# Will this change to a Trainium2 kernel pass its check?

The kernel runs 3 model parts in a row (unet, mamba780, pythia1b) on the 8 cores of one Trainium2 chip. It is written with Tile and Bass and kept as a source tree under src/, which a build step joins into one file. The check builds it, runs it in the instruction-level simulator with the race detector on, and compares the outputs with a reference. The source before the change passes.

## The change

~~~diff
--- a/src/schedule.py
+++ b/src/schedule.py
@@ -1,3 +1,4 @@
+from concourse import mybir
 from src.common import arena, stream
 from src.common.exchange import GAIN, PIECES, arrival, on_rank0_wait, sends_done
 from src.common.kernel import BF
@@ -143,7 +144,7 @@
 def pythia_layer(k):
     b = k.ps
     k.sp.wait_ge(k.sem("mo.xp"), 1)
-    k.sp.wait_ge(k.sem("mg.r24"), 64)
+    k.sp.wait_ge(k.sem("mg.l"), 16 * 5)
     stream.issue(k, pythia.L_PO, pythia.out(k) + pythia.down(k, 1))
     m_output.sum24(k, b[6])
     rows.partial_send(k, 0)
@@ -218,8 +219,9 @@
         pythia_layer(k)
         last_rows(k, y1)
         k.sp.wait_ge(*stream.loaded(k, pythia.L_DN1))
-    store(k, k.outs[0], y0)
-    for j, i in enumerate(rows.BLOCKS):
-        store(k, k.outs[1][128 * i : 128 * i + 128], y1[j])
-    k.nc.sync.dma_start(out=k.outs[2], in_=k.sb["y2row"][:])
+    with k.tc.manual_schedule(engines={mybir.EngineType.SP}):
+        store(k, k.outs[0], y0)
+        for j, i in enumerate(rows.BLOCKS):
+            store(k, k.outs[1][128 * i : 128 * i + 128], y1[j])
+        k.nc.sync.dma_start(out=k.outs[2], in_=k.sb["y2row"][:])
 
~~~

## Review

The diff alters one wait in pythia_layer. What do lines 81 to 160 of src/schedule.py place before and after that wait on the engine that waits?

~~~text
$ cat -n src/schedule.py | sed -n '81,160p'
81	    m_conv.taps(k, 0)
82	    decay.fades(k, 3, b[0])
83	    m_conv.taps(k, 1)
84	    decay.fades(k, 4, b[7])
85	    proj.gate(k, b[6], 2, "mn.dv", 2)
86	    gate.copy_z(k, 2, b[6])
87	    k.pool.wait_ge(k.sem("mj.pe"), 6)
88	    rows.residual(k)
89	    output.send_rows(k, y0)
90	    stream.issue_by(k.pool, k.sem("w.qkv"), pythia.attention(k, "kv"))
91	    rows.repeat(k)
92	    for x in (2, 3, 4):
93	        m_conv.taps(k, x)
94	    load_table(k, SILU)
95	    for x in range(5):
96	        m_conv.activate(k, x)
97	    ssd.link(k, b[7])
98	    proj.gate(k, b[6], 1, "mg.z", 1)
99	    gate.copy_z(k, 1, b[6])
100	    ssd.turn(k)
101	    ssd.values(k)
102	    k.pe.wait_ge(k.sem("mf.ac"), 16)
103	    proj.gate(k, b[6], 0, "mg.z", 2)
104	    gate.copy_z(k, 0, b[6])
105	    gate.silu(k, 2)
106	    k.pe.wait_ge(k.sem("mf.ac"), 18)
107	    ssd.states(k, b[7], b[0])
108	    for c in (1, 0):
109	        gate.silu(k, c)
110	    ssd.inside(k, 2, b[4])
111	    rows.spread(k, 0, b[1])
112	    rows.spread(k, 1, b[2])
113	    ssd.carried(k, 2, b[7])
114	    gate.gate(k, 2, b[4])
115	    ssd.inside(k, 1, b[5])
116	    ssd.carried_pe(k, 1, b[0])
117	    ssd.inside(k, 0, b[3])
118	    rows.spread(k, 2, b[1], (k.sem("mr.rx"), 1))
119	    gate.turn(k, 2, b[6])
120	    ssd.carried_dve(k, 1, b[0])
121	    m_output.partial24(k, b[7])
122	    k.pe.wait_ge(k.sem("mg.t"), 2)
123	    k.pe.wait_ge(k.sem("ms.dv"), 13)
124	    m_output.residual_rows(k, b[4], b[6])
125	    gate.gate(k, 1, b[5])
126	    rows.partial_pe(k, 0, b[7], (k.sem("mo.p24"), 1))
127	    rows.partial_pe(k, 1, b[5], (k.sem("mg.dv"), 2))
128	    p_prep.gains(k)
129	    rows.copy(k, 0, b[7])
130	    rows.copy(k, 1, b[5])
131	    m_output.residual_turn(k, b[0])
132	    gate.turn(k, 1, b[1])
133	    gate.gate(k, 0, b[3])
134	    rows.partial_pe(k, 2, b[4], (k.sem("mo.x"), 3))
135	    gate.turn(k, 0, b[2])
136	    rows.copy(k, 2, b[4])
137	    rows.squares_send(k)
138	    rows.partial_pe(k, 3, b[0], (k.sem("mo.x"), 4))
139	    rows.copy(k, 3, b[0])
140	    load_table(k, SQRT)
141	    rows.partial_pe(k, 4, b[3], (k.sem("mg.out"), 3))
142	    rows.copy(k, 4, b[3])
143	def pythia_layer(k):
144	    b = k.ps
145	    k.sp.wait_ge(k.sem("mo.xp"), 1)
146	    k.sp.wait_ge(k.sem("mg.r24"), 64)
147	    stream.issue(k, pythia.L_PO, pythia.out(k) + pythia.down(k, 1))
148	    m_output.sum24(k, b[6])
149	    rows.partial_send(k, 0)
150	    rows.partial_pe(k, 5, b[1], (k.sem("mg.t"), 3))
151	    rows.copy(k, 5, b[1])
152	    rows.partial_send(k, 1)
153	    p_norm.mean(k, b[6][:, 312:336])
154	    rows.partial_pe(k, 6, b[2], (k.sem("mg.t"), 4))
155	    rows.copy(k, 6, b[2])
156	    rows.squares_scale(k)
157	    p_norm.variance(k, b[6][:, 336:360])
158	    load_table(k, EXP)
159	    rows.partial_pe(k, 7, b[7], rows.copied(k, 0))
160	    rows.partial_pe(k, 8, b[5], rows.copied(k, 1))
~~~

The diff replaces a wait on mg.r24 by one on mg.l. Which lines in src increment, clear or wait on either semaphore?

~~~text
$ grep -rnE 'mg\.|"mg|r24|mo\.xp' src
src/mamba/output.py:12:    turn(k, [(dst, s["yT"][:, ch, 384 - LAST : 384]) for ch, dst in enumerate(rows)]).then_inc(k.sem("mo.xp"), 1)
src/mamba/output.py:14:    a.wait_ge(k.sem("mo.xp"), 1)
src/mamba/output.py:24:    turn(k, zip(columns(turned, 12, LAST), columns(x[:], 12))).then_inc(k.sem("mo.xp"), 1)
src/mamba/output.py:25:    a.wait_ge(k.sem("mo.xp"), 2)
src/mamba/output.py:30:    pe.wait_ge(k.sem("mg.t"), 1)
src/mamba/output.py:38:    here, sent = k.sem("mg.r24"), k.sem("mg.l")
src/mamba/output.py:39:    p.wait_ge(k.sem("mg.sq"), 1)
src/mamba/output.py:43:        to_all(k, s["r24"][:, :, 512 * n : 512 * n + 512], s["p24"][32 * n : 32 * n + LAST, :], "R (h a) c -> S (R a) h c", here, sent, h=2)
src/mamba/output.py:47:    pe.wait_ge(k.sem("mg.r24"), 64)
src/mamba/output.py:50:            mm = pe.matmul(bank[:, LAST * ch : LAST * ch + LAST], s["r24"][:, h, 128 * ch : 128 * ch + 128], s["pick"][0:96, 32 + 24 * h : 56 + 24 * h],
src/mamba/output.py:53:    v.wait_ge(k.sem("mg.r24"), 64)
src/mamba/rows.py:10:    deal(k, s["rx"][:, :, 0:1280], s["xt"][:, 0:3], "R (S a) i c -> S a i (R c)", k.sem("mr.x"), k.sem("mg.l"))
src/mamba/rows.py:26:    k.pool.wait_ge(k.sem("mg.sq"), 3)
src/mamba/rows.py:28:        deal(k, k.sb["ssr"][32 * n : 32 * n + ROWS], k.sb["ssq"][:], "R (S a) i -> S a R i", k.sem("mr.s"), k.sem("mg.l"))
src/mamba/rows.py:41:    for wait in ((k.sem("mg.t"), 2 + x // 3), *waits):
src/mamba/rows.py:53:    k.pool.wait_ge(k.sem("mg.r24"), 64)
src/mamba/gate.py:7:    k.act.activation(k.sb["sz"][:, c], bank[:, 0:MINE], ACT.Identity, scale=k.sb["rst"][:, c : c + 1]).then_inc(k.sem("mg.z"), 1)
src/mamba/gate.py:9:    k.act.wait_ge(k.sem("mg.z"), 3 - c)
src/mamba/gate.py:10:    k.act.activation(k.sb["sz"][:, c], k.sb["sz"][:, c], ACT.Silu).then_inc(k.sem("mg.ac"), 1)
src/mamba/gate.py:14:    v.wait_ge(k.sem("mg.ac"), 3 - c)
src/mamba/gate.py:18:        v.tensor_tensor(s["ysum"][:, c - 1], y, s["ysum"][:, c - 1], ALU.add).then_inc(k.sem("mg.dv"), 1)
src/mamba/gate.py:19:        v.wait_ge(k.sem("mg.dv"), 3 - c)
src/mamba/gate.py:21:    v.tensor_tensor(s["mg"][:, c], y, s["sz"][:, c], ALU.mult).then_inc(k.sem("mg.out"), 1)
src/mamba/gate.py:22:    a.wait_ge(k.sem("mg.out"), 3 - c)
src/mamba/gate.py:24:        a.wait_ge(k.sem("mg.sq"), 2 - c)
src/mamba/gate.py:25:    a.activation(s["sqj"][:], s["mg"][:, c], ACT.Square, accum_out=s["ssq"][:, c : c + 1]).then_inc(k.sem("mg.sq"), 1)
src/mamba/gate.py:29:    pe.wait_ge(k.sem("mg.out"), n)
src/mamba/gate.py:30:    turn_blocks(k, zip(columns(b, 3), columns(s["mg"][:, c], 3))).then_inc(k.sem("mg.pe"), 1)
src/mamba/gate.py:31:    v.wait_ge(k.sem("mg.pe"), n)
src/mamba/gate.py:35:        v.tensor_tensor(s["gT24"][:, :, 0:24], src[:, :, 104:128], gain.to_broadcast([128, 3, 24]), ALU.mult).then_inc(k.sem("mg.t"), 1)
src/mamba/gate.py:36:    v.tensor_tensor(s["gT"][:, :, 128 * c : 128 * c + 128], src, gain.to_broadcast([128, 3, 128]), ALU.mult).then_inc(k.sem("mg.t"), 1)
src/mamba/plan.py:11:PLAN += pack("UG", 0, [("rx", (ROWS, 3, CH), BF), ("r24", (96, 2, CH), BF), ("link", (P, 384), BF), ("put2", (P, 2, 128), BF), ("pb", (P, 2, CH), BF),
src/mamba/plan.py:22:PLAN += pack("MA", 0, [("sz", (P, 3, MINE), BF), ("mg", (P, 3, MINE), BF), ("gT", (P, 3, 384), BF), ("sqj", (P, MINE), BF)])
src/pythia/output.py:34:    deal(k, s["rv"][:], s["po"][:].rearrange("p c t -> p (c t)"), "R p (S f) -> S p R f", k.sem("po.r"), k.sem("mg.l"))
src/pythia/output.py:49:    to_all(k, s["y2row"][:], s["y2s"][:], "R p c -> S p (R c)", k.sem("po.y"), k.sem("mg.l"))
src/schedule.py:98:    proj.gate(k, b[6], 1, "mg.z", 1)
src/schedule.py:103:    proj.gate(k, b[6], 0, "mg.z", 2)
src/schedule.py:122:    k.pe.wait_ge(k.sem("mg.t"), 2)
src/schedule.py:127:    rows.partial_pe(k, 1, b[5], (k.sem("mg.dv"), 2))
src/schedule.py:141:    rows.partial_pe(k, 4, b[3], (k.sem("mg.out"), 3))
(45 lines in all)
~~~

The grep listed src/mamba/output.py lines 38-53 among the lines that handle mg.r24 and mg.l, and lines in rows.py and src/pythia/output.py that also pass mg.l. What does each semaphore count in output.py?

~~~text
$ cat -n src/mamba/output.py | sed -n '1,62p'
1	from src.common.exchange import to_all
2	from src.common.kernel import ALU, AXIS, BF
3	from src.common.roots import by_act
4	from src.common.stream import RING, TURN, ring
5	from src.common.turn import columns, turn
6	from src.mamba.config import EPS, INNER, LAST
7	from src.mamba.plan import L_O
8	def residual_rows(k, bank_a, bank_b):
9	    s, a = k.sb, k.act
10	    wide, fold, x = bank_a[:].bitcast(BF), bank_b[:].bitcast(BF), s["xrow"]
11	    rows = columns(wide[0:LAST], 8) + columns(fold[0:LAST], 2)
12	    turn(k, [(dst, s["yT"][:, ch, 384 - LAST : 384]) for ch, dst in enumerate(rows)]).then_inc(k.sem("mo.xp"), 1)
13	    by = x[:, 0:1280].rearrange("p (r q) -> p r q", q=160)
14	    a.wait_ge(k.sem("mo.xp"), 1)
15	    a.copy(by[:, :, 0:128], wide[0:LAST, 0:1024].rearrange("p (r q) -> p r q", q=128))
16	    for h in range(2):
17	        a.copy(by[:, :, 128 + h : 160 : 2], fold[0:LAST, 128 * h : 128 * h + 128].rearrange("p (r c) -> p r c", r=8)).then_inc(k.sem("mo.x"), 1)
18	    a.wait_ge(k.sem("mo.x"), 2)
19	    a.copy(x[:, 1280:1536], x[:, 0:256]).then_inc(k.sem("mo.x"), 1)
20	def residual_turn(k, bank):
21	    s, pe, a, x = k.sb, k.pe, k.act, k.sb["xrow"]
22	    turned = bank[:].bitcast(BF)[:, 0 : 12 * LAST]
23	    pe.wait_ge(k.sem("mo.x"), 3)
24	    turn(k, zip(columns(turned, 12, LAST), columns(x[:], 12))).then_inc(k.sem("mo.xp"), 1)
25	    a.wait_ge(k.sem("mo.xp"), 2)
26	    a.copy(s["xres"][:].rearrange("p c t -> p (c t)"), turned).then_inc(k.sem("mo.x"), 1)
27	def partial24(k, bank):
28	    s, pe, a, p = k.sb, k.pe, k.act, k.pool
29	    pe.wait_ge(ring(k, L_O), TURN * (L_O // RING + 1))
30	    pe.wait_ge(k.sem("mg.t"), 1)
31	    for m in range(3):
32	        for n in range(3):
33	            mm = pe.matmul(bank[32 * n : 32 * n + 32, :], s["gT24"][:, m], s["wor"][:, m, 512 * n : 512 * n + 512], start=(m == 0), stop=(m == 2),
34	                           tile_position=(0, 32 * n))
35	    mm.then_inc(k.sem("mo.pe24"), 1)
36	    a.wait_ge(k.sem("mo.pe24"), 1)
37	    a.copy(s["p24"][:], bank[0:96, :]).then_inc(k.sem("mo.p24"), 1)
38	    here, sent = k.sem("mg.r24"), k.sem("mg.l")
39	    p.wait_ge(k.sem("mg.sq"), 1)
40	    to_all(k, s["ssg24"][:].unsqueeze(2), s["ssq"][128 - LAST : 128, 2:3], "R p i -> S p R i", here, sent)
41	    p.wait_ge(k.sem("mo.p24"), 1)
42	    for n in range(3):
43	        to_all(k, s["r24"][:, :, 512 * n : 512 * n + 512], s["p24"][32 * n : 32 * n + LAST, :], "R (h a) c -> S (R a) h c", here, sent, h=2)
44	def sum24(k, bank):
45	    s, pe, v, dv = k.sb, k.pe, k.dve, k.sem("mo.dv24")
46	    bank_s = bank[:, 12 * LAST : 13 * LAST]
47	    pe.wait_ge(k.sem("mg.r24"), 64)
48	    for ch in range(12):
49	        for h in range(2):
50	            mm = pe.matmul(bank[:, LAST * ch : LAST * ch + LAST], s["r24"][:, h, 128 * ch : 128 * ch + 128], s["pick"][0:96, 32 + 24 * h : 56 + 24 * h],
51	                           start=(h == 0), stop=(h == 1))
52	    mm.then_inc(k.sem("mo.pe24"), 1)
53	    v.wait_ge(k.sem("mg.r24"), 64)
54	    v.tensor_reduce(s["rs24"][:], s["ssg24"][:], AXIS.X, ALU.add).then_inc(dv, 1)
55	    v.wait_ge(dv, 1)
56	    v.tensor_scalar(s["dgs"][:], s["eye"][0:LAST, 0:LAST], s["rs24"][:], None, ALU.mult).then_inc(dv, 1)
57	    pe.wait_ge(dv, 2)
58	    pe.matmul(bank_s, s["ones_f"][0:LAST, :], s["dgs"][:]).then_inc(k.sem("mo.pe24"), 1)
59	    v.wait_ge(k.sem("mo.pe24"), 3)
60	    v.tensor_scalar(s["rsb"][:], bank_s, 1.0 / INNER, EPS, ALU.mult, ALU.add).then_inc(dv, 1)
61	    by_act(k, s["rsb"][:], dv, 3, k.sem("mo.rs"), 1)
62	    v.wait_ge(dv, 4)
~~~

The grep listed src/mamba/rows.py lines 10 and 28 as passing mg.l. In what order does rows.py issue its transfers on that semaphore and what do they count?

~~~text
$ cat -n src/mamba/rows.py | sed -n '1,75p'
1	from src.common.exchange import deal, to_rank0
2	from src.common.kernel import ALU, AXIS
3	from src.common.roots import by_pool
4	from src.mamba.config import CH, EPS, INNER, ROWS
5	BLOCKS = (2, 1, 0)
6	WHO = "ddadaaaaa"
7	def residual(k):
8	    s, p = k.sb, k.pool
9	    p.wait_ge(k.sem("un.y"), 4)
10	    deal(k, s["rx"][:, :, 0:1280], s["xt"][:, 0:3], "R (S a) i c -> S a i (R c)", k.sem("mr.x"), k.sem("mg.l"))
11	def repeat(k):
12	    k.pool.wait_ge(k.sem("mr.x"), 16)
13	    k.pool.tensor_copy(k.sb["rx"][:, :, 1280:CH], k.sb["rx"][:, :, 0:256]).then_inc(k.sem("mr.dup"), 1)
14	def spread(k, j, bank, *waits):
15	    s, i = k.sb, BLOCKS[j]
16	    for wait in ((k.sem("mr.dup"), 1), *waits):
17	        k.pe.wait_ge(*wait)
18	    for n in range(3):
19	        mm = k.pe.matmul(bank[32 * n : 32 * n + 32, :], s["eye_bf"][0:ROWS, 0:32], s["rx"][:, i, 512 * n : 512 * n + 512], tile_position=(0, 32 * n))
20	    mm.then_inc(k.sem("mr.sp"), 1)
21	    k.act.wait_ge(k.sem("mr.sp"), j + 1)
22	    k.act.copy(s["rxs"][:, i], bank[0:96, :]).then_inc(k.sem("mr.rx"), 1)
23	def squares_begin(k):
24	    k.pool.memset(k.sb["ssr"][:], 1.0)
25	def squares_send(k):
26	    k.pool.wait_ge(k.sem("mg.sq"), 3)
27	    for n in range(3):
28	        deal(k, k.sb["ssr"][32 * n : 32 * n + ROWS], k.sb["ssq"][:], "R (S a) i -> S a R i", k.sem("mr.s"), k.sem("mg.l"))
29	def squares_scale(k):
30	    v, dv, rs = k.dve, k.sem("mr.dv"), k.sb["rs"][:]
31	    v.wait_ge(k.sem("mr.s"), 48)
32	    v.tensor_reduce(rs, k.sb["ssr"][:].rearrange("p r i -> p i r"), AXIS.X, ALU.add).then_inc(dv, 1)
33	    v.wait_ge(dv, 1)
34	    v.tensor_scalar(rs, rs, 1.0 / INNER, EPS, ALU.mult, ALU.add).then_inc(dv, 1)
35	    k.pool.wait_ge(dv, 2)
36	    by_pool(k, rs).then_inc(k.sem("mr.pool"), 1)
37	def copied(k, x):
38	    return k.sem(f"mr.e{WHO[x]}"), WHO[: x + 1].count(WHO[x])
39	def partial_pe(k, x, bank, *waits):
40	    s, pe, i, n = k.sb, k.pe, BLOCKS[x // 3], x % 3
41	    for wait in ((k.sem("mg.t"), 2 + x // 3), *waits):
42	        pe.wait_ge(*wait)
43	    for m in range(3):
44	        mm = pe.matmul(bank[:], s["gT"][:, m, 128 * i : 128 * i + 128], s["wor"][:, m, 512 * n : 512 * n + 512], start=(m == 0), stop=(m == 2))
45	    mm.then_inc(k.sem("mr.pe"), 1)
46	def copy(k, x, bank):
47	    j, n = x // 3, x % 3
48	    eng = {"a": k.act, "d": k.dve}[WHO[x]]
49	    dst = (k.sb["pb"][:, j] if j < 2 else k.sb["pb2"][:])[:, 512 * n : 512 * n + 512]
50	    eng.wait_ge(k.sem("mr.pe"), x + 1)
51	    (eng.copy if WHO[x] == "a" else eng.tensor_copy)(dst, bank[:]).then_inc(copied(k, x)[0], 1)
52	def partial_send(k, j):
53	    k.pool.wait_ge(k.sem("mg.r24"), 64)
54	    for x in range(3 * j, 3 * j + 3):
55	        k.pool.wait_ge(*copied(k, x))
56	    deal(k, k.sb["rb"][:, BLOCKS[j]], k.sb["pb"][:, j] if j < 2 else k.sb["pb2"][:], "R (S a) c -> S (R a) c", k.sem(f"mr.r{j}"), k.sem("mr.l"))
57	def finish(k, j, bank, *waits):
58	    s, pe, v, i = k.sb, k.pe, k.dve, BLOCKS[j]
59	    for wait in ((k.sem(f"mr.r{j}"), 16), *waits):
60	        pe.wait_ge(*wait)
61	    for n in range(3):
62	        mm = pe.matmul(bank[32 * n : 32 * n + 32, :], s["pick"][:, 0:32], s["rb"][:, i, 512 * n : 512 * n + 512], tile_position=(0, 32 * n))
63	    mm.then_inc(k.sem("mr.fin"), 1)
64	    for wait in ((k.sem("mr.fin"), j + 1), (k.sem("mr.pool"), 1), (k.sem("mr.rx"), 3)):
65	        v.wait_ge(*wait)
66	    v.scalar_tensor_tensor(s["yb"][0:96, i], bank[0:96, :], s["rs"][:, i : i + 1], s["rxs"][:, i], ALU.mult, ALU.add).then_inc(k.sem("mr.y"), 1)
67	def send(k, dram, j):
68	    out = dram.rearrange("(s a) c -> s a c", s=8)
69	    def moves(r):
70	        return [(out[r, :, 512 * n : 512 * n + 512], k.sb["yb"][32 * n : 32 * n + ROWS, BLOCKS[j]]) for n in range(3)]
71	    k.pool.wait_ge(k.sem("mr.y"), j + 1)
72	    k.act.wait_ge(k.sem("mr.y"), j + 1)
73	    for dst, src in moves(0):
74	        k.act.dma_start(out=dst, in_=src).then_inc(k.sem(f"mo.own{j}"), 16)
75	    to_rank0(k, moves, f"mo.rows{j}")
~~~

schedule.py line 147 issues pythia.out and pythia.down(k, 1) after the wait that was changed. Which tiles do these loads write and where does the Pythia plan place them?

~~~text
$ cat -n src/pythia/plan.py | sed -n '1,75p'
1	from src.common.arena import pack
2	from src.common.kernel import BF, F32, P
3	from src.mamba.plan import L_KP, LOADS as MAMBA_LOADS
4	from src.pythia.config import CHUNKS, HEAD, NROWS, OWN, TOK, UP
5	PLAN = pack("PK", 0, [("kT", (P, 2, TOK, 128), BF), ("pwq", (P, CHUNKS, HEAD), BF), ("pwk", (P, CHUNKS, HEAD), BF), ("pwv", (P, CHUNKS, HEAD), BF),
6	                      ("vp", (P, TOK, HEAD), BF)])
7	PLAN += pack("MA", 0, [("kp", (P, TOK, HEAD), BF)])
8	PLAN += pack("UW", 0, [("wup", (P, CHUNKS, 128 * UP), BF)])
9	PLAN += [("wdown", (P, UP, 2048), BF, "MW", 0), ("pwo", (P, 2, 2048), BF, "MW", 32768)]
10	PLAN += pack("SPARE", 3584, [("prow", (NROWS, 128), BF), ("pcol", (P, NROWS), F32), ("rot", (64, 64), BF)])
11	PLAN += pack("UA", 1280, [("y2row", (TOK, 2048), BF)])
12	PLAN += pack("UA", 6400, [
13	    ("xT", (P, CHUNKS, TOK), BF), ("ha", (P, CHUNKS, TOK), BF), ("hm", (P, CHUNKS, TOK), BF), ("pgain", (P, 4, CHUNKS, TOK), BF), ("pt1", (P, CHUNKS, TOK), BF),
14	    ("xf", (P, OWN, TOK), F32), ("xsq", (P, OWN, TOK), BF), ("xh", (P, OWN, TOK), BF), ("rsb", (P, TOK), F32), ("lnm", (P, TOK), F32), ("lnr", (P, TOK), F32),
15	    ("dgs", (TOK, TOK), F32), ("qk", (P, 2, 2, TOK), BF), ("vT", (P, 2, TOK), F32), ("prod", (P, 2, TOK), F32), ("sS", (P, TOK), F32),
16	    ("pe1", (TOK, 130), BF), ("pT", (P, TOK), BF), ("dg2", (TOK, 2, TOK), F32), ("rp", (P, 2, TOK), F32), ("mixT", (P, 2, TOK), BF),
17	    ("upb", (P, UP, TOK), F32), ("hid", (P, UP, TOK), BF), ("eye8", (P, 128), BF)])
18	PLAN += pack("MA", 0, [("rv", (P, 8, 2 * TOK), F32), ("po", (P, CHUNKS, TOK), F32), ("ysl", (P, 2, TOK), F32),
19	                          ("y2s", (TOK, HEAD), BF), ("smx", (TOK, 4), F32)])
20	L_VP, L_UP0, L_UP1, L_DN0, L_PO, L_DN1 = range(MAMBA_LOADS, MAMBA_LOADS + 6)
21	def _thirds(dst, src, cuts):
22	    return [(dst[:, a:b], src[:, a:b]) for a, b in zip(cuts, cuts[1:])]
23	def _rows(x):
24	    return x.rearrange("(k p) n -> p k n", p=128)
25	def early(k):
26	    past = k.ins["pythia1b_k_past"].rearrange("b o s e -> s (b o) e")
27	    return [_thirds(k.sb["kp"], past, (0, 8, 16, 24))]
28	def attention(k, names):
29	    return [(k.sb[f"pw{x}"][:], _rows(k.ins[f"pythia1b_w_{x}"])) for x in names]
30	def values(k):
31	    return [_thirds(k.sb["vp"], k.ins["pythia1b_v_past"].rearrange("b o s e -> s (b o) e"), (0, 8, 16, 24))]
32	def up(k, half):
33	    cuts = (0, 3, 6, 8) if half == 0 else (8, 11, 14, 16)
34	    return [_thirds(k.sb["wup"], _rows(k.ins["pythia1b_w_up"]), cuts)]
35	def down(k, half):
36	    cuts = (0, 2, 3, 4) if half == 0 else (4, 6, 7, 8)
37	    return [_thirds(k.sb["wdown"], _rows(k.ins["pythia1b_w_down"]), cuts)]
38	def out(k):
39	    o, w = _rows(k.ins["pythia1b_w_o"]), k.sb["pwo"]
40	    return [[(w[:, 0], o[:, 0]), (w[:, 1, 0:1024], o[:, 1, 0:1024]), (w[:, 1, 1024:2048], o[:, 1, 1024:2048])]]
~~~

The Pythia plan imports pack from src.common.arena and puts pwo at MW 32768. How does src/common/arena.py place tiles?

~~~text
$ cat -n src/common/arena.py | sed -n '1,80p'
1	from contextlib import contextmanager
2	from src.common.kernel import BF, F32, P
3	BASE, END = 16640, 229344
4	SIZES = dict(CONST=8192, UW=33280, UG=23040, UA=19968, MO=9216, PK=49152, MA=27648, MW=29696, YT=7680, SPARE=4832)
5	START, _at = {}, BASE
6	for _name, _size in SIZES.items():
7	    START[_name] = _at
8	    _at += _size
9	assert _at <= END and not any(x % 256 for x in START.values()), START
10	def pack(region, byte, tensors):
11	    rows = []
12	    for name, shape, dtype in tensors:
13	        size = 2 if dtype == BF else 4
14	        for n in shape[1:]:
15	            size *= n
16	        rows.append((name, shape, dtype, region, byte))
17	        byte += (size + 31) // 32 * 32
18	    assert byte <= SIZES[region], (region, name, byte)
19	    return rows
20	def place(k, plan):
21	    for name, shape, dtype, region, byte in plan:
22	        k.sb[name] = k.nc.alloc_sbuf_tensor_at(name, list(shape), dtype, offset=START[region] + byte)
23	def banks(k):
24	    for i in range(8):
25	        k.ps[i] = k.nc.alloc_psum_tensor(f"bank{i}", [P, 512], F32)
26	@contextmanager
27	def section(k, name, ready=(), engines=("pe", "act", "dve", "pool", "sp")):
28	    k.sb.touched, k.ps.touched, done = frozenset(), frozenset(), {}
29	    with k.tc.tile_critical(name=name, done=done):
30	        yield
31	        tiles = [t[:] for t in (*(k.sb[n] for n in sorted(k.sb.touched)), *(k.ps[i] for i in sorted(k.ps.touched)))]
32	        for e in engines:
33	            fin = k.sem(f"{name}.{e}")
34	            getattr(k, e).nop().then_inc(fin, 1)
35	            done[(fin, 1)] = tiles
36	        for sem, tensors in ready:
37	            done[(k.sem(sem), 1)] = [t[:] for t in tensors]
~~~

The Pythia plan puts pwo at MW 32768 with 8192 bytes, past the 29696 bytes of MW. What does src place in YT, SPARE and MW, which those bytes may overlap?

~~~text
$ grep -rnE '"(YT|SPARE|MW)"' src
src/mamba/plan.py:8:PLAN += pack("MW", 0, [("wub", (P, KC, WIDTH), BF), ("wz", (P, KC, MINE), BF), ("wdt", (P, KC, HEADS), BF)])
src/pythia/plan.py:9:PLAN += [("wdown", (P, UP, 2048), BF, "MW", 0), ("pwo", (P, 2, 2048), BF, "MW", 32768)]
src/pythia/plan.py:10:PLAN += pack("SPARE", 3584, [("prow", (NROWS, 128), BF), ("pcol", (P, NROWS), F32), ("rot", (64, 64), BF)])
src/unet/plan.py:55:    ("yT", (P, CHUNKS, 384), BF, "YT", 0),
~~~

residual_rows reads yT before mo.xp rises. Which other lines of src read or write yT, wub, wz, wdt, pwo or wdown, whose bytes may be shared?

~~~text
$ grep -rnE 'yT|wub|"wz"|wdt|pwo|wdown|mj\.pe' src
src/mamba/proj.py:5:    y, w = k.sb["yT"], k.sb["wub"]
src/mamba/proj.py:8:        (bank, lambda ch, at=at: w[:, ch, at : at + 128], lambda ch, a, b: y[:, ch, a:b], k.sem("mj.pe")) for bank, at in zip(banks, (U, BC, BC + 128))])
src/mamba/proj.py:10:    y, w = k.sb["yT"], k.sb["wdt"]
src/mamba/proj.py:14:        whole(k, bank[:, 6 * i : 6 * i + 6], lambda ch: y[:, ch, 128 * i : 128 * i + 128], lambda ch: w[:, ch], k.sem("mj.pe"))
src/mamba/proj.py:16:    whole(k, bank[:, 0:384], lambda ch: k.sb["wub"][:, ch, U + at : U + at + 128], lambda ch: k.sb["yT"][:, ch], k.sem("mj.pe"))
src/mamba/proj.py:18:    y, w = k.sb["yT"], k.sb["wz"]
src/mamba/proj.py:20:    whole(k, bank[:, 0:MINE], lambda ch: y[:, ch, 128 * i : 128 * i + 128], lambda ch: w[:, ch], k.sem("mj.pe"))
src/mamba/norm.py:8:    y, sq = k.sb["yT"], k.sb["sq"]
src/mamba/output.py:12:    turn(k, [(dst, s["yT"][:, ch, 384 - LAST : 384]) for ch, dst in enumerate(rows)]).then_inc(k.sem("mo.xp"), 1)
src/mamba/decay.py:8:    v.wait_ge(k.sem("mj.pe"), 6)
src/mamba/gate.py:5:    k.act.wait_ge(k.sem("mj.pe"), 11 - c)
src/mamba/plan.py:8:PLAN += pack("MW", 0, [("wub", (P, KC, WIDTH), BF), ("wz", (P, KC, MINE), BF), ("wdt", (P, KC, HEADS), BF)])
src/mamba/plan.py:42:    wub, w = k.sb["wub"], {x: k.ins[f"mamba780_w_{x}"] for x in "zu"}
src/mamba/plan.py:45:    for dst, src in ((wub[:, :, U:BC], mine), (wub[:, :, BC:WIDTH], w["u"][:, 3072:3328]), (k.sb["wz"], w["z"])):
src/mamba/plan.py:49:    dst, src = k.sb["wdt"], k.ins["mamba780_w_dt"]
src/mamba/conv.py:12:    v.wait_ge(k.sem("mj.pe"), READY[x])
src/mamba/prep.py:62:    for n, name in enumerate(("wub", "wz", "wdt")):
src/mamba/prep.py:64:        if name == "wdt":
src/mamba/prep.py:69:        v.wait_ge(done, 14 * n + (1 if name == "wdt" else 10))
src/pythia/output.py:20:            pe.matmul(bank[:, TOK * o : TOK * o + TOK], s["pwo"][:, m, 128 * o : 128 * o + 128], s["mixT"][:, m], start=False, stop=False, skip_group_check=True)
src/pythia/output.py:26:            mm = pe.matmul(bank[:, TOK * o : TOK * o + TOK], s["wdown"][:, j, 128 * o : 128 * o + 128], s["hid"][:, j], start=False,
src/pythia/plan.py:9:PLAN += [("wdown", (P, UP, 2048), BF, "MW", 0), ("pwo", (P, 2, 2048), BF, "MW", 32768)]
src/pythia/plan.py:37:    return [_thirds(k.sb["wdown"], _rows(k.ins["pythia1b_w_down"]), cuts)]
src/pythia/plan.py:39:    o, w = _rows(k.ins["pythia1b_w_o"]), k.sb["pwo"]
src/schedule.py:60:    k.sp.wait_ge(k.sem("mj.pe"), 8)
src/schedule.py:87:    k.pool.wait_ge(k.sem("mj.pe"), 6)
src/unet/output.py:15:    gather160(k, 4, s["yT"], s["x0"][:, 0:384], s["x1"], CUT, y, 2)
src/unet/plan.py:55:    ("yT", (P, CHUNKS, 384), BF, "YT", 0),
~~~

The new wait counts local completions of several broadcasts on mg.l. Which lines of docs say how a wait on partial counts of one semaphore from several DMAs is judged?

~~~text
$ grep -rnE 'partial (count|wait|sum)|share[sd]? (a|one|the same) semaphore|same semaphore|one semaphore|semaphore race|completes? (first|out)|remote_dma_broadcast' docs
(library or docs, not printed)
~~~

The grep on yT listed norm.py line 8 as naming yT and sq, and plan.py puts pwo from MW byte 32768, over yT from byte 3072. On which engine does norm.py read yT and who waits for it?

~~~text
$ cat -n src/mamba/norm.py | sed -n '1,40p'
1	from src.common.exchange import arrival
2	from src.common.kernel import ACT, ALU
3	from src.common.roots import by_pool
4	from src.mamba.config import CH, CHUNKS, EPS
5	GATHER = 4
6	SPLIT = (("mn.sqd", range(0, 6)), ("mn.sqa", range(6, 10)))
7	def squares(k):
8	    y, sq = k.sb["yT"], k.sb["sq"]
9	    for eng in (k.dve, k.act):
10	        for piece, value in (("A", 48), ("F", 96), ("B", 48)):
11	            eng.wait_ge(arrival(k, GATHER, piece), value)
12	    for ch in SPLIT[0][1]:
13	        k.dve.tensor_tensor(sq[:, ch], y[:, ch], y[:, ch], ALU.mult).then_inc(k.sem("mn.sqd"), 1)
14	    for ch in SPLIT[1][1]:
15	        k.act.activation(sq[:, ch], y[:, ch], ACT.Square).then_inc(k.sem("mn.sqa"), 1)
16	def sums(k, bank):
17	    s, pe, v, tp, dv = k.sb, k.pe, k.dve, k.sem("mn.pe"), k.sem("mn.dv")
18	    for name, chunks in SPLIT:
19	        pe.wait_ge(k.sem(name), len(chunks))
20	    for i in range(3):
21	        for ch in range(CHUNKS):
22	            mm = pe.matmul(bank[:, i : i + 1], s["sq"][:, ch, 128 * i : 128 * i + 128], s["wcol"][:, ch : ch + 1], start=(ch == 0), stop=(ch == 9))
23	    mm.then_inc(tp, 1)
24	    v.wait_ge(tp, 1)
25	    v.tensor_scalar(s["rst"][:], bank[:, 0:3], 1.0 / CH, EPS, ALU.mult, ALU.add).then_inc(dv, 1)
26	    k.pool.wait_ge(dv, 1)
27	    by_pool(k, s["rst"][:]).then_inc(k.sem("mn.pool"), 1)
28	def spread(k, bank):
29	    s, pe, tp = k.sb, k.pe, k.sem("mn.pe")
30	    pe.wait_ge(k.sem("mn.pool"), 1)
31	    for i in range(3):
32	        mm = pe.matmul(bank[:, 128 * i : 128 * i + 128], s["rst"][:, i : i + 1].to_broadcast([128, 128]), s["eye"][:])
33	    mm.then_inc(tp, 1)
34	    k.dve.wait_ge(tp, 2)
35	    k.dve.tensor_copy(s["Rb"][:], bank[:, 0:384]).then_inc(k.sem("mn.dv"), 1)
~~~

The grep on mg.l and mg.r24 listed gate.py lines 21 to 36 as raising mg.out, mg.sq and mg.t. On which waits does mg.sq rise to 1 and to 3, the values that Pool waits for before the four sends of partial24 and before the squares sends?

~~~text
$ cat -n src/mamba/gate.py | sed -n '1,37p'
1	from src.common.kernel import ACT, ALU, BF
2	from src.common.turn import columns, turn as turn_blocks
3	from src.mamba.config import MINE
4	def copy_z(k, c, bank):
5	    k.act.wait_ge(k.sem("mj.pe"), 11 - c)
6	    k.act.wait_ge(k.sem("mn.pool"), 1)
7	    k.act.activation(k.sb["sz"][:, c], bank[:, 0:MINE], ACT.Identity, scale=k.sb["rst"][:, c : c + 1]).then_inc(k.sem("mg.z"), 1)
8	def silu(k, c):
9	    k.act.wait_ge(k.sem("mg.z"), 3 - c)
10	    k.act.activation(k.sb["sz"][:, c], k.sb["sz"][:, c], ACT.Silu).then_inc(k.sem("mg.ac"), 1)
11	def gate(k, c, bank):
12	    s, v, a = k.sb, k.dve, k.act
13	    v.wait_ge(k.sem("ms.pe"), 10 - 2 * c)
14	    v.wait_ge(k.sem("mg.ac"), 3 - c)
15	    y = bank[:, 0:MINE]
16	    if c:
17	        v.wait_ge(k.sem("ms.dv"), 14 - c)
18	        v.tensor_tensor(s["ysum"][:, c - 1], y, s["ysum"][:, c - 1], ALU.add).then_inc(k.sem("mg.dv"), 1)
19	        v.wait_ge(k.sem("mg.dv"), 3 - c)
20	        y = s["ysum"][:, c - 1]
21	    v.tensor_tensor(s["mg"][:, c], y, s["sz"][:, c], ALU.mult).then_inc(k.sem("mg.out"), 1)
22	    a.wait_ge(k.sem("mg.out"), 3 - c)
23	    if c < 2:
24	        a.wait_ge(k.sem("mg.sq"), 2 - c)
25	    a.activation(s["sqj"][:], s["mg"][:, c], ACT.Square, accum_out=s["ssq"][:, c : c + 1]).then_inc(k.sem("mg.sq"), 1)
26	def turn(k, c, bank):
27	    s, pe, v, n = k.sb, k.pe, k.dve, 3 - c
28	    b = bank[:].bitcast(BF)
29	    pe.wait_ge(k.sem("mg.out"), n)
30	    turn_blocks(k, zip(columns(b, 3), columns(s["mg"][:, c], 3))).then_inc(k.sem("mg.pe"), 1)
31	    v.wait_ge(k.sem("mg.pe"), n)
32	    src = b[:, 0:384].rearrange("p (m t) -> p m t", m=3)
33	    gain = s["gcol"][:, 14:17].unsqueeze(2)
34	    if c == 2:
35	        v.tensor_tensor(s["gT24"][:, :, 0:24], src[:, :, 104:128], gain.to_broadcast([128, 3, 24]), ALU.mult).then_inc(k.sem("mg.t"), 1)
36	    v.tensor_tensor(s["gT"][:, :, 128 * c : 128 * c + 128], src, gain.to_broadcast([128, 3, 128]), ALU.mult).then_inc(k.sem("mg.t"), 1)
~~~

The grep on shared semaphores pointed to line 152 of docs/trainium-docs/engines/05-dma-engines.md. What does a wait below the full total mean while several DMAs share one semaphore?

~~~text
$ cat -n docs/trainium-docs/engines/05-dma-engines.md | sed -n '140,190p'
(library or docs, not printed)
~~~

Line 152 of the DMA page answers for two transfers that count on the same semaphore and are both under way: a wait for the count up to the earlier one may pass while that one is still landing, because engines that finish early on the later one supply the missing counts. norm.py reads yT on DVE and Activation, and PE waits for those reads at lines 18-19 before residual_rows. gate.py raises mg.sq on Activation without the sends. What does the check report for the wait on mg.l?

## Verdict

1. SP waited for mg.r24 at 64, the arrivals of the four broadcasts in output.py lines 40-43. It now waits for mg.l at 80, a count of local completions, before loading pwo and the second half of wdown.
2. Memory: pwo (MW 32768, 8192 bytes) covers yT from byte 3072 and the start of SPARE, where no other tile is placed; wdown covers wz. PE reads wz and yT in program order before mo.xp reaches 1, and norm.py lines 18-19 make PE wait for the reads by DVE and Activation. SP still waits for mo.xp, so these readers are closed.
3. Count: mg.l is passed to one send in rows.py line 10, four in output.py lines 40-43, three in rows.py line 28 and two in src/pythia/output.py. The value 80 is meant for the first five.
4. squares_send waits for mg.sq at 3 alone and starts its three sends behind the four, with no wait on mg.l or on SP. Their increments can fill the 80 while an earlier send is in flight. Nothing orders them with the SP wait. This weighs most and fires as a semaphore race.

Forecast: semaphore race.

## The check

~~~text
tile_stack_unet_mamba780_pythia1b.py: 39 modules, 1858 lines
E   concourse.bass_interp.WorkerRaceCondition: Worker process crashed during simulation: 1 (exit code 1), 4 (exit code 1), 5 (exit code 1), 6 (exit code 1), 7 (exit code 1), 8 (exit code 1)
E   Worker 1 raised bass_rust.SemaphoreRace: Pool (I-2566) increments semaphore 180 from 80 to 96 and is not ordered after SP (I-2586)'s wait for it >= 80, which can be met by Pool (I-2016) (incremented it to 16), Pool (I-2475) (incremented it to 32), Pool (I-2477) (incremented it to 48), Pool (I-2478) (incremented it to 64), Pool (I-2479) (incremented it to 80) and also by Pool (I-2475) (incremented it to 32), Pool (I-2477) (incremented it to 48), Pool (I-2478) (incremented it to 64), Pool (I-2479) (incremented it to 80) and this update: on hardware the wait may pass after either.
E   (The other workers' errors are in this exception's `raised`, and on stderr.)
1 failed
~~~

## Finding the cause

The message names the SP wait at 80 and a Pool increment from 80 to 96, unordered. How does src define k.sem, and which lines use mr.l or mg.l?

~~~text
$ grep -rnE 'def sem|alloc_semaphore|"mr\.l"|"mg\.l"|"agl"|"p2p"|semaphores?\b' src
src/mamba/output.py:38:    here, sent = k.sem("mg.r24"), k.sem("mg.l")
src/mamba/rows.py:10:    deal(k, s["rx"][:, :, 0:1280], s["xt"][:, 0:3], "R (S a) i c -> S a i (R c)", k.sem("mr.x"), k.sem("mg.l"))
src/mamba/rows.py:28:        deal(k, k.sb["ssr"][32 * n : 32 * n + ROWS], k.sb["ssq"][:], "R (S a) i -> S a R i", k.sem("mr.s"), k.sem("mg.l"))
src/mamba/rows.py:56:    deal(k, k.sb["rb"][:, BLOCKS[j]], k.sb["pb"][:, j] if j < 2 else k.sb["pb2"][:], "R (S a) c -> S (R a) c", k.sem(f"mr.r{j}"), k.sem("mr.l"))
src/pythia/output.py:34:    deal(k, s["rv"][:], s["po"][:].rearrange("p c t -> p (c t)"), "R p (S f) -> S p R f", k.sem("po.r"), k.sem("mg.l"))
src/pythia/output.py:49:    to_all(k, s["y2row"][:], s["y2s"][:], "R p c -> S p (R c)", k.sem("po.y"), k.sem("mg.l"))
src/schedule.py:147:    k.sp.wait_ge(k.sem("mg.l"), 16 * 5)
src/schedule.py:200:    k.pool.wait_ge(k.sem("agl"), PIECES * 5)
src/schedule.py:201:    k.pool.wait_ge(k.sem("mg.l"), 16 * 10)
src/schedule.py:202:    k.pool.wait_ge(k.sem("mr.l"), 16 * 3)
src/common/exchange.py:13:    local = k.sem("agl")
src/common/exchange.py:37:            k.pool.remote_dma(dst, src, k.sem(sem), k.sem("p2p"), peer.peer_pid, peer.peer_routing_id, mask)
src/common/exchange.py:49:            k.pool.wait_ge(k.sem("p2p"), calls * len(engines(r)))
src/common/kernel.py:20:    def sem(self, name):
src/common/kernel.py:22:            self.sems[name] = self.tc.alloc_semaphore(name.replace(".", "_"))
src/unet/conv.py:36:        a.wait_ge(k.sem("agl"), PIECES * n)
src/unet/attention.py:105:        v.wait_ge(k.sem("agl"), PIECES * 3)
~~~

The two sends in src/pythia/output.py lines 34 and 49 also count on mg.l. What does Pool wait for before each, and does that follow the pwo load behind the SP wait?

~~~text
$ cat -n src/pythia/output.py | sed -n '8,60p'
8	    k.dve.tensor_scalar(k.sb["eye8"][:], k.sb["eye"][:], 0.125, None, ALU.mult).then_inc(k.sem("po.dv"), 1)
9	    b = k.sb["pcol"]
10	    k.dve.tensor_tensor(b[:, B_O : B_O + 2], b[:, B_O : B_O + 2], b[:, B_DOWN : B_DOWN + 2], ALU.add).then_inc(k.sem("po.dv"), 1)
11	def partial(k, bank):
12	    s, pe = k.sb, k.pe
13	    pe.wait_ge(k.sem("po.dv"), 1)
14	    pe.wait_ge(k.sem("pn.ac"), 1)
15	    pe.matmul(bank[:, 0 : TOK * CHUNKS], s["eye8"][:], s["xT"][:].rearrange("p c t -> p (c t)"), start=True, stop=False, skip_group_check=True)
16	    pe.wait_ge(ring(k, L_PO), TURN * (L_PO // RING + 1))
17	    pe.wait_ge(k.sem("pa.dv"), 11)
18	    for o in range(CHUNKS):
19	        for m in range(2):
20	            pe.matmul(bank[:, TOK * o : TOK * o + TOK], s["pwo"][:, m, 128 * o : 128 * o + 128], s["mixT"][:, m], start=False, stop=False, skip_group_check=True)
21	    for load in (L_DN0, L_DN1):
22	        pe.wait_ge(ring(k, load), TURN * (load // RING + 1))
23	    pe.wait_ge(k.sem("pf.ac"), 1)
24	    for o in range(CHUNKS):
25	        for j in range(UP):
26	            mm = pe.matmul(bank[:, TOK * o : TOK * o + TOK], s["wdown"][:, j, 128 * o : 128 * o + 128], s["hid"][:, j], start=False,
27	                           stop=(j == UP - 1), skip_group_check=True)
28	    mm.then_inc(k.sem("po.pe"), 1)
29	def send(k, bank):
30	    s, v, p, dv = k.sb, k.dve, k.pool, k.sem("po.dv")
31	    v.wait_ge(k.sem("po.pe"), 1)
32	    v.tensor_copy(s["po"][:].rearrange("p c t -> p (c t)"), bank[:, 0 : TOK * CHUNKS]).then_inc(dv, 1)
33	    p.wait_ge(dv, 3)
34	    deal(k, s["rv"][:], s["po"][:].rearrange("p c t -> p (c t)"), "R p (S f) -> S p R f", k.sem("po.r"), k.sem("mg.l"))
35	def reduce_dve(k):
36	    s, v, dv = k.sb, k.dve, k.sem("po.dv")
37	    v.wait_ge(k.sem("po.r"), 16)
38	    v.tensor_reduce(s["ysl"][:].rearrange("p m t -> p (m t)"), s["rv"][:].rearrange("p r f -> p f r"), AXIS.X, ALU.add).then_inc(dv, 1)
39	    v.wait_ge(dv, 4)
40	    bias = s["pcol"][:, B_O : B_O + 2].unsqueeze(2).to_broadcast([128, 2, TOK])
41	    v.tensor_tensor(s["ysl"][:], s["ysl"][:], bias, ALU.add).then_inc(dv, 1)
42	def rows(k, bank):
43	    s, pe, v, p, dv = k.sb, k.pe, k.dve, k.pool, k.sem("po.dv")
44	    pe.wait_ge(dv, 5)
45	    turn(k, [(dst, s["ysl"][:, m]) for m, dst in enumerate(columns(bank[0:TOK], 2))]).then_inc(k.sem("po.pe"), 1)
46	    v.wait_ge(k.sem("po.pe"), 2)
47	    v.tensor_copy(s["y2s"][:], bank[0:TOK, 0:HEAD]).then_inc(dv, 1)
48	    p.wait_ge(dv, 6)
49	    to_all(k, s["y2row"][:], s["y2s"][:], "R p c -> S p (R c)", k.sem("po.y"), k.sem("mg.l"))
~~~

kernel.py lines 20-22 allocate semaphores by name; mr.l serves three sends and one wait, at schedule.py line 202. Pythia's output.py shows that its first send follows PE's wait for L_PO through po.pe and po.dv, and the second follows the first on Pool. Does counting the squares sends on mr.l, with the final waits at 112 and 96, clear the race?

SemaphoreRace names semaphore 180, likely mg.l: a Pool increment from 80 to 96 is not ordered after SP's wait for 80. That wait is the new schedule.py line 147. The five increments to 80 match rows.residual (rows.py line 10) and the four sends of partial24 (output.py lines 40-43). The increment to 96 is likely the first of the three squares_send broadcasts (rows.py line 28): Pool waits there for mg.sq at 3 alone, so its completions can replace one of an earlier send. The two later sends on mg.l, in src/pythia/output.py, follow PE's wait for the pwo load, which SP issues after its wait, so they are ordered. Counting the squares sends on mr.l, whose one wait is Pool's final one, leaves five sends that can meet SP's wait.

~~~diff
--- a/src/mamba/rows.py
+++ b/src/mamba/rows.py
@@ -25,7 +25,7 @@
 def squares_send(k):
     k.pool.wait_ge(k.sem("mg.sq"), 3)
     for n in range(3):
-        deal(k, k.sb["ssr"][32 * n : 32 * n + ROWS], k.sb["ssq"][:], "R (S a) i -> S a R i", k.sem("mr.s"), k.sem("mg.l"))
+        deal(k, k.sb["ssr"][32 * n : 32 * n + ROWS], k.sb["ssq"][:], "R (S a) i -> S a R i", k.sem("mr.s"), k.sem("mr.l"))
 def squares_scale(k):
     v, dv, rs = k.dve, k.sem("mr.dv"), k.sb["rs"][:]
     v.wait_ge(k.sem("mr.s"), 48)
--- a/src/schedule.py
+++ b/src/schedule.py
@@ -198,8 +198,8 @@
         on_rank0_wait(k, f"mo.rows{j}", GAIN, f"y1.{j}")
     k.pool.wait_ge(k.sem("po.y"), 16)
     k.pool.wait_ge(k.sem("agl"), PIECES * 5)
-    k.pool.wait_ge(k.sem("mg.l"), 16 * 10)
-    k.pool.wait_ge(k.sem("mr.l"), 16 * 3)
+    k.pool.wait_ge(k.sem("mg.l"), 16 * 7)
+    k.pool.wait_ge(k.sem("mr.l"), 16 * 6)
     sends_done(k, 4)
 def store(k, out, dram):
     with k.tc.If(k.rank(k.sp) == 0):
~~~

The check likely passes. SP's wait for mg.l at 80 is met by five sends, the two later ones are ordered behind it by the pwo load, and the final Pool waits match seven sends on mg.l and six on mr.l. The early load overlaps no live reader in the lines read.

~~~text
tile_stack_unet_mamba780_pythia1b.py: 39 modules, 1858 lines
Relative error of output 0 in the simulator: 2.766e-03
Relative error of output 1 in the simulator: 4.697e-03
Relative error of output 2 in the simulator: 5.477e-03
1 passed
~~~

The fix was run again with one part left out at a time (lines of the changed kernel):
- src/mamba/rows.py:28: needed; without it: E   concourse.bass_interp.WorkerRaceCondition: Worker process crashed during simulation: 5 (exit code 1), 7 (exit code 1), 8 (exit code 1)
- src/schedule.py:201: needed; without it: E   concourse.bass_interp.DeadlockException: Deadlock detected!

## Why

The new src/schedule.py line 147 makes SP wait for mg.l at 80, meant for the send in rows.residual and the four in partial24. squares_send (src/mamba/rows.py line 28) put three more sends on mg.l, and Pool waits there for mg.sq at 3, not for SP. The run raised SemaphoreRace on semaphore 180, by its counts mg.l: a Pool increment from 80 to 96 was not ordered after SP's wait and could help to meet it. With the squares sends on mr.l and the final waits at 112 and 96 the kernel passed.

In these runs, SP's wait for mg.l at 80 failed beside squares sends that nothing ordered behind it, while waits held at mg.l's full total, or at 80 with Pythia's two later sends ordered behind it through the pwo load.

Read before the verdict: src/schedule.py:81-160, src/mamba/output.py:1-62, src/mamba/rows.py:1-75, src/pythia/plan.py:1-75, src/common/arena.py:1-80, src/mamba/norm.py:1-40, src/mamba/gate.py:1-37, docs/trainium-docs/engines/05-dma-engines.md:140-190.
